# Will this change to a Trainium2 kernel pass its check?

The kernel runs 4 model parts in a row (falcon, t5enc, olmo, t5dec) on the 8 cores of one Trainium2 chip. It is written with Tile and Bass and kept as a source tree under src/, which a build step joins into one file. The check builds it, runs it in the instruction-level simulator with the race detector on, and compares the outputs with a reference. The source before the change passes.

## The change

~~~diff
--- a/src/olmo/layer.py
+++ b/src/olmo/layer.py
@@ -25,7 +25,7 @@
     def __init__(self, program, ins, out):
         super().__init__(program, ins, out, PLAN)
         self.sc, self.pr, self.pn, self.pts, self.x2ps, self.yn = {}, {}, {}, {}, {}, {}
-        self.gu, self.fs, self.gu_fresh, self.ys = {}, {}, set(), []
+        self.w, self.gu, self.fs, self.gu_fresh, self.ys = {}, {}, {}, set(), []
     def load_tables(self):
         with self.nc.allow_non_contiguous_dma(reason="rows of 128 bytes"):
             self.stream(table_loads(self), together=True, name="olmo_tables")
@@ -43,8 +43,6 @@
     def qkv(self, x):
         self.xT, self.xown = [t.rearrange("p (k t) -> p k t", t=P) for t in x.tiles], x.own
         attention_tiles(self)
-        self.gate_up = gate_up_loads(self)
-        self.stream(self.gate_up[:GATE_UP_EARLY], in_flight=IN_FLIGHT, name="olmo_gate_up")
         self.nc.scalar.preload_act_table_set("natural_log_exp_and_others")
         q0 = self.bank(0, [P, CW], F32, "q0")
         project(self, q0, "w_q", 0)
@@ -65,6 +63,8 @@
     def attention(self, fill):
         fill(0, 7)
         qk_scales(self, 6)
+        self.gate_up = gate_up_loads(self)
+        self.stream(self.gate_up[:GATE_UP_EARLY], behind=self.ex.arrived["ssq"], name="olmo_gate_up")
         for i in range(NT):
             scale_keys(self, i)
         for i in range(NT):
--- a/src/olmo/plan.py
+++ b/src/olmo/plan.py
@@ -13,7 +13,7 @@
     "mix_all0": 32, "mix_all1": 36, "y_all0": 40, "y_all1": 44.125, "y_own0": 48.25, "y_own1": 48.78125, "ssq_all": 49.5,
     **{f"{name}{i}": 66 + 4 * i + n for n, name in enumerate(TABLES) for i in range(NT)},
     "wd0": 58, "wd1": 66, "wd2": 148, "wd3": 196,
-    "sel4": 90.78125,
+    "sel4": 202,
     "ang": 163.0625, "gq": 203.5, "gk": 204, "ga": 95, "gm": 95.5,
     "wo0": 91, "wo1": 81.75, "late": 96,
     **{f"w{name}{n}": at + 4 * j for n, at in enumerate((50, 58, 132, 140, 96, 104)) for j, name in enumerate("gu")},
@@ -25,7 +25,7 @@
 SLOTS = 7
 LATE_SLOTS = 2
 IN_FLIGHT = 4
-GATE_UP_EARLY = 4
+GATE_UP_EARLY = 2
 def name_slots(ex):
     for name in ("ssq", "mix0", "mix1", "y1"):
         ex.slot(name)
@@ -51,7 +51,7 @@
     angles = [Load(ang, by_tile(ins[m][:, :]), ang[:, j, :, :]) for j, m in enumerate(("cos", "sin"))]
     return [*gains, Load(s.tile("gm", [P, CW]), blocks), *angles]
 def qkv_loads(s):
-    s.w, loads = {}, []
+    loads = []
     for m in ("w_q", "w_k", "w_v"):
         src, s.w[m] = s.ins[m].rearrange("(r p i) n -> p r i n", p=P, i=2), {}
         for h in range(2):
--- a/src/schedule.py
+++ b/src/schedule.py
@@ -7,7 +7,7 @@
 from src.t5dec.layer import Decoder
 from src.t5enc.config import input_shard_spec as spec_t5enc
 from src.t5enc.layer import Encoder
-from src.t5enc.plan import LATE_SLOTS
+from src.t5enc.plan import FIRST_SLOTS, LATE_SLOTS
 LAYERS = {
     "falcon": (Falcon, spec_falcon),
     "t5enc": (Encoder, spec_t5enc),
@@ -50,13 +50,13 @@
             olmo.down_product(load_more=t5dec.load_more)
         with stage("olmo.final_rows"):
             x = olmo.final_rows(begin_next=t5dec.begin, load_more=t5dec.load_rest)
-    with t5dec.exchange(olmo.late_landings(), LATE_SLOTS_OLMO):
+    with t5dec.exchange([*olmo.late_landings(), *t5enc.first_landings()], LATE_SLOTS_OLMO + FIRST_SLOTS):
         with stage("olmo.late_rows"):
             olmo.late_rows(t5dec.ex)
         with stage("t5dec.self_attention"):
             t5dec.self_attention(x)
         with stage("t5dec.cross_attention"):
-            x2 = t5dec.cross_attention()
+            x2 = t5dec.cross_attention(t5enc.send_first)
         with stage("t5dec.feed_forward"):
             t5dec.feed_forward(x2)
 
--- a/src/t5dec/layer.py
+++ b/src/t5dec/layer.py
@@ -44,7 +44,8 @@
         self.stream(cross_loads(self), behind=self.ex.arrived[f"mem{OWN_TILES - 1}"], desc=BUSY, name="t5dec_cross")
         self.stream(hidden_loads(self, DOWN_AHEAD), desc=FREE, name="t5dec_up")
         self._project_self()
-    def cross_attention(self):
+    def cross_attention(self, send_first):
+        send_first(self.ex)
         self.ex.settle("shared")
         cross_attention(self)
         self.keep_warm(WARM_MIX2, 3)
--- a/src/t5dec/plan.py
+++ b/src/t5dec/plan.py
@@ -14,8 +14,9 @@
     "g_a_row": 84, "g_c_row": 84, "g_m_row": 84.5,
     "mix1_all": 0, "u1_all": 4, "mix2_all": 8, "u2_all": 12, "outg": 16, "hid_all": 74,
     "kT": 28, "hT": 40, "v": 44,
+    "co_sq": 92, "co_row": 92.5, "x2n": 93, "rsb3": 94, **{f"hid{n}": 94.25 + 0.25 * n for n in range(1, 5)}, "res": 95.5,
 }
-SHELVES = ((48, 58), (166, 172), (96, 104))
+SHELVES = ((48, 58), (166, 172))
 PLAN = Plan(PLACES, SHELVES, dict(units=(1, 0)))
 SLOTS = 3 + 4 + 1 + 5 + 4 + 1 + 2
 def landing_tiles(st):
--- a/src/t5enc/ffn.py
+++ b/src/t5enc/ffn.py
@@ -1,6 +1,6 @@
 from src.common.arena import flat
 from src.common.handover import rows_to_owners
-from src.common.hw import CW, P, tokens
+from src.common.hw import CW, ENG, N_CORES, P, tokens
 from src.common.order import let_sync_see
 from src.common.products import (
     accumulate, evacuate, gelu, onto_every, onto_halves, onto_tokens, plus, times, times_rows, transpose_blocks,
@@ -80,14 +80,20 @@
     transpose_blocks(e, turned, [out[:, m, :] for m in range(2)])
     evacuate(e, "act", rows[:].rearrange("t (q m) -> t m q", m=2), turned)
     rows_to_owners(e.ex, ("own", i), e.own_rows[:, i, :], rows[:], settle=group_of(i))
-    e.ex.to_rank0(("rows", i), rows_view(e, i), [(slice(0, CW), rows[:])], own=True, settle="rows")
 def store_out(e, i):
-    if i < HANDED:
-        e.arrive("out", i, [out_view(e, i)], hold=True)
     e.store(e.out[i * P : (i + 1) * P, :], flat(rows_view(e, i)))
-    if i == NT - 1:
-        return
-    seen = [rows_view(e, i)] + [out_view(e, i), hid_view(e, i)] * (i < HANDED)
+    if i < NT - 1:
+        let_sync_see(e, [rows_view(e, i)], one_by_one=True)
+def send_first_rows(e):
+    def store(lo, hi):
+        for i in range(HANDED):
+            dst = e.out[i * P : (i + 1) * P, :].rearrange("(r t) (b c) -> (t b) r c", r=N_CORES, b=N_CORES)
+            e.nc.sync.dma_start(dst, e.first_rows[:, :, i * CW : (i + 1) * CW])
+    pieces, engines = [(slice(0, HANDED * CW), flat(e.own_rows))], (ENG.Pool, ENG.SP)
+    e.ex.to_rank0("first", e.first_rows, pieces, store=store, own=True, settle="first", engines=engines)
+def await_out(e, i):
+    e.arrive("out", i, [out_view(e, i)], hold=True)
+    seen = [out_view(e, i), hid_view(e, i)]
     if i == 0:
         seen += [mix_view(e, n) for n in range(NT)] + [t[:] for t in (*e.xy, *e.ssq)]
     let_sync_see(e, seen, one_by_one=True)
--- a/src/t5enc/layer.py
+++ b/src/t5enc/layer.py
@@ -11,7 +11,9 @@
 from src.t5enc.config import (
     ATTENTION, DH, FEED_FORWARD, HANDED, HAND_OVER, LATE, LATE_ROWS, NF, NT, START,
 )
-from src.t5enc.ffn import down, ffn_unit, ffn_up, hand_out, send_hid, send_out, store_out
+from src.t5enc.ffn import (
+    await_out, down, ffn_unit, ffn_up, hand_out, send_first_rows, send_hid, send_out, store_out,
+)
 from src.t5enc.oproj import ffn_columns, ffn_row, ffn_stats, project_o, residual_t, send_xy
 from src.t5enc.plan import (
     O_BANK, PLAN, PT_BANKS, RINGS, SCRATCH, SLOTS, S_BANKS, ZONE, attention_tiles, bias_loads, down_loads,
@@ -79,6 +81,12 @@
     def store_late_rows(self):
         for i in range(HANDED, NT):
             store_out(self, i)
+    def first_landings(self):
+        return [self.tile("first_rows", [P, 8, HANDED * CW])]
+    def send_first(self, ex):
+        self.ex = ex
+        with self.nc.named_scope("t5enc.first_rows"):
+            send_first_rows(self)
     def _constants(self):
         nc = self.nc
         self.consts.make_late()
@@ -156,7 +164,7 @@
         def load(n):
             self.load_next[n](self.ex.arrived.get(("out", 1)))
         return {
-            "F": up, "G": unit, "Z": lambda i: send_hid(self, i), "D": dn, "W": lambda i: store_out(self, i), "L": load,
+            "F": up, "G": unit, "Z": lambda i: send_hid(self, i), "D": dn, "W": lambda i: await_out(self, i), "L": load,
             "I": load_down,
         }
 
--- a/src/t5enc/plan.py
+++ b/src/t5enc/plan.py
@@ -19,6 +19,7 @@
     "xyp0": 89, "xyp1": 89.5, "xyp2": 90, "sq0": 90.5, "sq1": 91, "sq2": 91.5,
     "w_o": 188, "v": 196, "xres": 199.0625, "own_rows": 204.5,
     **{f"hid{n}": 76 + 1.25 * n for n in range(N_SEND)}, **{f"outp{n}": 79.75 + 0.5 * n for n in range(N_OUT)},
+    "first_rows": 96,
     **{f"gu{n}": 81.75 + 0.5 * n for n in range(N_GU)}, **{f"gl{n}": 83.25 + 0.25 * n for n in range(N_GU)},
     **{f"rb2_{n}": 84 + 0.5 * n for n in range(2)}, **{f"sst{n}": 85 + 0.5 * n for n in range(2)},
 }
@@ -33,7 +34,8 @@
 SCRATCH = PT_O + N_PT * T * 2
 LATE_HID = (NT - 2, NT - 1)
 LATE_SLOTS = len(LATE_HID) + NT - HANDED + 3
-SLOTS = 3 * NT - len(LATE_HID) + len(SSQ_GROUPS) + 3 * HANDED + 3
+FIRST_SLOTS = 2
+SLOTS = 3 * NT - len(LATE_HID) + len(SSQ_GROUPS) + 2 * HANDED + 2
 def slots(landed):
     return flat(landed).rearrange("p (k t) -> p k t", t=P)
 def mix_view(e, i):
@@ -46,7 +48,7 @@
 def out_view(e, i):
     return view(e.scratch, OUT_O + 4096 * i, [8, CW])
 def rows_view(e, i):
-    return view(e.scratch, OUT_O + 4096 * (i if i >= HANDED else i + HANDED), [8, CW])
+    return view(e.scratch, OUT_O + 4096 * i, [8, CW])
 def ssq_group(i):
     return next(n for n, group in enumerate(SSQ_GROUPS) if i in group)
 def ssq_view(e, i):
~~~

## Review

The diff moves "sel4" to 202, drops (96, 104) from the SHELVES of t5dec, and places "first_rows" at 96. It also moves the start of the olmo gate_up stream. Which tiles does src/olmo/plan.py place near 202 and 96, and what do gate_up_loads and its early loads cover?

~~~text
$ cat -n src/olmo/plan.py | sed -n '1,80p'
1	from concourse import bass
2	from src.common.arena import Plan, flat, view
3	from src.common.constants import mark, zero_one
4	from src.common.hw import ALU, CW, D, F32, KD, N_CORES, P
5	from src.common.stream import Load, by_tile, on_all, weight
6	from src.olmo.config import F, FT, H, NT, T, YW
7	TABLES = ("ca_q", "sa_q", "ca_k", "sa_k")
8	PLACES = {
9	    "w_q0": 20, "w_q1": 24, "w_k0": 28, "w_k1": 188, "w_v0": 192, "w_v1": 196,
10	    "prob0": 20, "prob1": 21, "qh0": 23, "kh0": 23.5, "qh1": 24, "kh1": 24.5,
11	    "x2T": 20, **{f"hT{m}": 28 + m / 2 for m in range(FT)}, "yn0": 188, "yn1": 192,
12	    **{f"part{i}_{n}": 188 + 4 * i + n for i in range(NT) for n in range(4)},
13	    "mix_all0": 32, "mix_all1": 36, "y_all0": 40, "y_all1": 44.125, "y_own0": 48.25, "y_own1": 48.78125, "ssq_all": 49.5,
14	    **{f"{name}{i}": 66 + 4 * i + n for n, name in enumerate(TABLES) for i in range(NT)},
15	    "wd0": 58, "wd1": 66, "wd2": 148, "wd3": 196,
16	    "sel4": 90.78125,
17	    "ang": 163.0625, "gq": 203.5, "gk": 204, "ga": 95, "gm": 95.5,
18	    "wo0": 91, "wo1": 81.75, "late": 96,
19	    **{f"w{name}{n}": at + 4 * j for n, at in enumerate((50, 58, 132, 140, 96, 104)) for j, name in enumerate("gu")},
20	    "wg6": 116, "wu6": 156,
21	}
22	SHELVES = ((0, 20), (74, 76))
23	PLAN = Plan(PLACES, SHELVES)
24	BEHIND = {"y0": "ssq", "part0": "mix0", "part1": "mix1", "x": "ssq"}
25	SLOTS = 7
26	LATE_SLOTS = 2
27	IN_FLIGHT = 4
28	GATE_UP_EARLY = 4
29	def name_slots(ex):
30	    for name in ("ssq", "mix0", "mix1", "y1"):
31	        ex.slot(name)
32	    for name, before in BEHIND.items():
33	        ex.share(name, before)
34	def landing_tiles(s):
35	    s.lands(s.tile("ssq_all", [4 * N_CORES, P], F32))
36	    s.mix_all = s.lands(*s.numbered("mix_all", NT, [P, N_CORES, H, P]))
37	    s.y_all = s.lands(*s.numbered("y_all", NT, [P, N_CORES, YW], F32))
38	    s.y_own = s.lands(*s.numbered("y_own", NT, [P, YW], F32))
39	    s.part_all0 = view(flat(s.y_all[0]), 0, [N_CORES, CW])
40	    s.part_all1 = [view(flat(s.y_all[1]), 1024 * n, [512]) for n in range(4)]
41	    s.x_next, s.rows1 = flat(s.mix_all[0]), flat(s.mix_all[1], keep=2)
42	def attention_tiles(s):
43	    s.make(dict(stat=[4], rsc=[4]), F32)
44	    s.make(dict(qT=[H, T], kT=[H, T]))
45	    s.v, s.sm = s.numbered("v", NT, [P, CW]), s.numbered("sm", NT, [P, 8], F32)
46	    s.qr, s.kr = s.numbered("qr", NT, [P, CW], F32), s.numbered("kr", NT, [P, CW], F32)
47	def table_loads(s):
48	    ins, ang = s.ins, s.tile("ang", [P, 2, NT, 64])
49	    gains = [on_all(s.tile(name, [P, CW]), ins[m][:]) for name, m in (("gq", "g_qn"), ("gk", "g_kn"), ("ga", "g_a2"))]
50	    blocks = bass.AP(ins["g_m2"], 0, [[0, P // N_CORES], [CW, N_CORES], [1, CW]])
51	    angles = [Load(ang, by_tile(ins[m][:, :]), ang[:, j, :, :]) for j, m in enumerate(("cos", "sin"))]
52	    return [*gains, Load(s.tile("gm", [P, CW]), blocks), *angles]
53	def qkv_loads(s):
54	    s.w, loads = {}, []
55	    for m in ("w_q", "w_k", "w_v"):
56	        src, s.w[m] = s.ins[m].rearrange("(r p i) n -> p r i n", p=P, i=2), {}
57	        for h in range(2):
58	            t = s.tile(f"{m}{h}", [P, 4, 2, CW])
59	            loads.append(Load(t, src[:, 4 * h : 4 * h + 4, :, :]))
60	            s.w[m] |= {8 * h + 2 * r + i: t[:, r, i, :] for r in range(4) for i in range(2)}
61	    return loads
62	def o_loads(s):
63	    return [weight(s, f"wo{n}", [P, KD // 2, CW], "w_o", by_tile, cut) for n, cut in enumerate((slice(0, 8), slice(8, 16)))]
64	def gate_up_loads(s):
65	    s.wgu, s.wgu_tile, loads = {}, {}, []
66	    views = [s.ins[m].rearrange("(r p i) n -> p r i n", p=P, i=2) for m in ("w_gate", "w_up")]
67	    cuts = (0, 1, 2, 3, 4, 5, 6, 8)
68	    for lo, hi in zip(cuts, cuts[1:]):
69	        for j in range(2):
70	            t = s.tile(f"w{'gu'[j]}{lo}", [P, hi - lo, 2, F])
71	            loads.append(Load(t, views[j][:, lo:hi, :, :]))
72	            for r in range(lo, hi):
73	                s.wgu[j, r], s.wgu_tile[j, r] = t[:, r - lo, :, :], t
74	    return loads
75	def down_loads(s):
76	    s.wd = s.numbered("wd", 4, [P, 2, D])
77	    src = by_tile(s.ins["w_down"][:, :])
78	    return [Load(s.wd[q], src[:, 2 * q : 2 * q + 2, :]) for q in range(4)]
79	def make_matrices(s):
80	    each = [dict(base=-4 * r, pattern=[[-1, 4]], step=1) for r in range(N_CORES)]
~~~

Lines 15 and 16 place "wd3" at 196 and "sel4" at 90.78125; line 76 gives "wd3" the shape [P, 2, D]. Line 67 gives the cuts, and "wg1" lies at 58 by line 19, so the first four loads are wg0, wu0, wg1 and wu1. Where in src/olmo/layer.py, which the diff changes, do the gate_up streams start?

~~~text
$ cat -n src/olmo/layer.py | sed -n '1,80p'
1	from contextlib import contextmanager
2	from src.common.exchange import TO_OWNERS
3	from src.common.handover import Handed, rows_to_all
4	from src.common.hw import CW, F32, KD, P
5	from src.common.products import evacuate, keep_warm_in
6	from src.common.program import Layer
7	from src.olmo.attention import (
8	    exponents, heads_T, mix_heads, normalize, open_scores, probs_T, qk_scales, row_max, scale_keys, scale_queries,
9	    scores,
10	)
11	from src.olmo.config import NT, T
12	from src.olmo.ffn import down, down_late_last, finish_hidden, gate_up, gate_up_open
13	from src.olmo.final import (
14	    add_partials, fold_partials, norm_and_add, own_rows, rows_to_rank0, send_partials, square_rows,
15	)
16	from src.olmo.oproj import o_project, x_part, y_norm, y_parts
17	from src.olmo.plan import (
18	    GATE_UP_EARLY, IN_FLIGHT, PLAN, SLOTS, attention_tiles, down_loads, gate_up_loads, landing_tiles,
19	    make_late_matrices, make_matrices, name_slots, o_loads, qkv_loads, table_loads,
20	)
21	from src.olmo.qkv import (
22	    negated_sines, project, project_rotate, rope_tables, rotate, send_statistics, sum_squares,
23	)
24	class Olmo(Layer):
25	    def __init__(self, program, ins, out):
26	        super().__init__(program, ins, out, PLAN)
27	        self.sc, self.pr, self.pn, self.pts, self.x2ps, self.yn = {}, {}, {}, {}, {}, {}
28	        self.gu, self.fs, self.gu_fresh, self.ys = {}, {}, set(), []
29	    def load_tables(self):
30	        with self.nc.allow_non_contiguous_dma(reason="rows of 128 bytes"):
31	            self.stream(table_loads(self), together=True, name="olmo_tables")
32	    def early(self):
33	        def attention(behind):
34	            self.stream(qkv_loads(self), behind=behind, name="olmo_qkv")
35	        return attention, lambda _: make_matrices(self), lambda _: self.stream(o_loads(self), name="olmo_o")
36	    @contextmanager
37	    def exchange(self, also, slots):
38	        landing_tiles(self)
39	        self.lands(*also)
40	        with self.block(SLOTS + slots):
41	            name_slots(self.ex)
42	            yield
43	    def qkv(self, x):
44	        self.xT, self.xown = [t.rearrange("p (k t) -> p k t", t=P) for t in x.tiles], x.own
45	        attention_tiles(self)
46	        self.gate_up = gate_up_loads(self)
47	        self.stream(self.gate_up[:GATE_UP_EARLY], in_flight=IN_FLIGHT, name="olmo_gate_up")
48	        self.nc.scalar.preload_act_table_set("natural_log_exp_and_others")
49	        q0 = self.bank(0, [P, CW], F32, "q0")
50	        project(self, q0, "w_q", 0)
51	        negated_sines(self)
52	        v = self.vps = [self.bank(4 + i, [P, CW], F32, f"v{i}") for i in range(NT)]
53	        sum_squares(self, q0, 0, 0)
54	        for i in range(NT):
55	            rope_tables(self, i, "q", self.gq[:])
56	            rope_tables(self, i, "k", self.gk[:])
57	        rotate(self, q0, "q", 0, self.qr[0])
58	        project_rotate(self, 1, 0, 2)
59	        project_rotate(self, 0, 1, 1)
60	        project_rotate(self, 1, 1, 3)
61	        project(self, v[0], "w_v", 0, range(0, 4))
62	        send_statistics(self, 6)
63	        project(self, v[0], "w_v", 0, range(4, KD))
64	        evacuate(self, "act", self.v[0][:], v[0][:])
65	    def attention(self, fill):
66	        fill(0, 7)
67	        qk_scales(self, 6)
68	        for i in range(NT):
69	            scale_keys(self, i)
70	        for i in range(NT):
71	            scale_queries(self, i)
72	        open_scores(self, 0, (2, 3))
73	        project(self, self.vps[1], "w_v", 1, range(0, 5))
74	        heads_T(self, self.kh0, self.kT, 0, 0, "dve")
75	        heads_T(self, self.qh0, self.qT, 0, 1, "act")
76	        heads_T(self, self.kh1, self.kT, 1, 4, "dve")
77	        heads_T(self, self.qh1, self.qT, 1, 7, "act")
78	        scores(self, 0)
79	        open_scores(self, 1, (6, 0))
80	        scores(self, 1)
~~~

Lines 46 and 47 start the early gate_up loads in qkv. Where in lines 81 to 150 is the remainder of the gate_up list streamed, and what precedes the down loads that take "wd3"?

~~~text
$ cat -n src/olmo/layer.py | sed -n '81,150p'
81	        row_max(self, 0, 0)
82	        row_max(self, 0, 1)
83	        exponents(self, 0, 0)
84	        exponents(self, 0, 1)
85	        row_max(self, 1, 0)
86	        project(self, self.vps[1], "w_v", 1, range(5, 11))
87	        self.keep_warm(1, 1)
88	        normalize(self, 0, 0)
89	        normalize(self, 0, 1)
90	        exponents(self, 1, 0)
91	        row_max(self, 1, 1)
92	        exponents(self, 1, 1)
93	        probs_T(self, 0, (4, 1))
94	        mix_heads(self, 0, (2, 3))
95	        project(self, self.vps[1], "w_v", 1, range(11, KD))
96	        evacuate(self, "act", self.v[1][:], self.vps[1][:])
97	        self.tile("x2T", [P, KD, T])
98	        self.keep_warm(1, 0)
99	        normalize(self, 1, 0)
100	        normalize(self, 1, 1)
101	        probs_T(self, 1, (4, 5))
102	        mix_heads(self, 1, (6, 7))
103	        make_late_matrices(self)
104	    def output_projection(self, fill):
105	        x_part(self, 0, (0, 1))
106	        fill(1, 6)
107	        fill(2, 7)
108	        o_project(self, 0, (4, 5))
109	        o_project(self, 1, (4, 5))
110	        x_part(self, 1, (6, 7))
111	        fill(3, 5)
112	        fill(4, 5)
113	        loads = [*self.gate_up[GATE_UP_EARLY:], *down_loads(self)]
114	        self.stream(loads, behind=self.ex.arrived["y0"], in_flight=IN_FLIGHT, name="olmo_down")
115	        keep_warm_in(self, self.x2ps[1, 0][:], 3)
116	    def hidden(self, store_late, load_next):
117	        y_norm(self, 0)
118	        y_parts(self, 0, (2, 3))
119	        store_late()
120	        early, late = range(0, 4), range(4, 8)
121	        gate_up_open(self, early)
122	        gate_up(self, early, range(0, 2), slice(0, P))
123	        y_norm(self, 1)
124	        y_parts(self, 1, (4, 5))
125	        gate_up(self, early, range(0, 2), slice(P, T))
126	        gate_up_open(self, late)
127	        gate_up(self, late, range(0, 2))
128	        gate_up(self, range(0, 8), range(2, 14))
129	        load_next()
130	        self.nc.scalar.preload_act_table_set("silu_and_others")
131	        finish_hidden(self, range(14, KD))
132	        for i in range(NT):
133	            self.ex.broadcast("yown", self.y_own[i][:], self.ys[i][:], settle="part", **TO_OWNERS)
134	        self.ex.arrive("yown", self.y_own, hold=True)
135	    def down_product(self, load_more):
136	        self.nc.scalar.preload_act_table_set("natural_log_exp_and_others")
137	        self.tile("late", [P, 4, CW], F32)
138	        self.part = [self.tiles([f"part{i}_{n}" for n in range(4)], [P, 512]) for i in range(NT)]
139	        down_late_last(self, 0, (0, 1, 2), (0, 1, 2))
140	        for n in range(4):
141	            if n == 3:
142	                down(self, 0, n, (n,))
143	            send_partials(self, 0, n, "part0")
144	        load_more(self.ex.last_send)
145	        self.ex.arrive("part0", [self.part_all0])
146	        down(self, 1, 0, (5,))
147	        send_partials(self, 1, 0, "part1")
148	        own_rows(self, 4)
149	        down(self, 1, 1, (6,))
150	        send_partials(self, 1, 1, "part1")
~~~

Old lines 46 and 47 started four loads in qkv with in_flight; the change starts two in attention after qk_scales, behind arrived["ssq"] and without in_flight. Lines 113 and 114 then send twelve more gate_up loads and four down loads from one stream with IN_FLIGHT. Line 5 of src/olmo/plan.py imports Load from src/common/stream.py. How does stream order loads there, and what do behind and in_flight wait for?

~~~text
$ cat -n src/common/stream.py | sed -n '1,80p'
1	from src.common.hw import P
2	from src.common.order import hold_back
3	SEMS = 16
4	BUSY, FREE = 2048, 8192
5	class Load:
6	    def __init__(self, tile, src, out=None, queue="sync"):
7	        self.tile, self.src, self.out, self.queue = tile, src, tile[:] if out is None else out, queue
8	def by_partition(src):
9	    return src.rearrange("(p k) n -> p k n", p=P)
10	def by_tile(src):
11	    return src.rearrange("(k p) n -> p k n", p=P)
12	def weight(layer, name, shape, src, rows=by_partition, cut=None):
13	    whole = rows(layer.ins[src][:, :])
14	    return Load(layer.tile(name, shape), whole if cut is None else whole[:, cut, :])
15	def as_row(tile, src):
16	    return Load(tile, src.rearrange("(o c) -> o c", o=1))
17	def on_all(tile, src):
18	    return Load(tile, src.unsqueeze(0).broadcast_to((P, src.shape[0])))
19	class Section:
20	    def __init__(self, ins):
21	        self.ins = ins
22	class Stream:
23	    def __init__(self, tc):
24	        self.tc, self.nc, self.turn = tc, tc.nc, 0
25	        self.sems, self.seen = [tc.alloc_semaphore(f"stream{n}") for n in range(SEMS)], {}
26	    def _turns(self, loads, together):
27	        turns, count = [], {}
28	        for n in range(len(loads)):
29	            sem = self.sems[(self.turn + (0 if together else n)) % SEMS]
30	            count[sem.name] = count.get(sem.name, 0) + 16
31	            turns.append((sem, count[sem.name]))
32	        self.turn += 1 if together else len(loads)
33	        return [turns[-1]] * len(loads) if together else turns
34	    def __call__(self, loads, *, behind=None, in_flight=SEMS, desc=None, together=False, name="loads"):
35	        turns, done = self._turns(loads, together), {}
36	        for load, turn in zip(loads, turns):
37	            tile = load.tile.tensor.name
38	            assert self.seen.setdefault(tile, loads) is loads, f"{tile} is in two lists: its parts would load in turn"
39	            done.setdefault(turn, []).append(load.tile)
40	        with self.tc.tile_critical(done=done, name=name):
41	            section = self.tc.active_crit_inst
42	            for n, (load, (sem, _)) in enumerate(zip(loads, turns)):
43	                queue = getattr(self.nc, load.queue)
44	                if n >= in_flight and not together:
45	                    queue.wait_ge(*turns[n - in_flight])
46	                how = {} if desc is None else {"max_dma_last_dim": desc}
47	                queue.dma_start(out=load.out, in_=load.src, **how).then_inc(sem, 16)
48	        if behind is not None:
49	            hold_back(self.tc, section, behind, "leave the DMA engines to the exchange")
50	        return Section(section)
51	    def plain(self, queue, dst, src):
52	        return getattr(self.nc, queue).dma_start(dst, src)
~~~

Lines 40 to 47 issue a stream as one tile_critical section whose done map names all its tiles, and in_flight is a wait on an earlier load. Hazard: with GATE_UP_EARLY 2, wg1 (58) and wu1 (62) move into the section that also loads wd0 (58). Where in src/ are tile, numbered, tile_critical, hold_back, D, F and the gate_up readers defined?

~~~text
$ grep -rnE 'tile_critical|def (tile|tiles|numbered|hold_back|lands|make|gate_up|gate_up_open|down|finish_hidden|place|flat|view|fill)\b|^(D|F|FT|T|CW|KD|P|NT|N_CORES)\b.*=|sel4|wgu|seen_by|first_rows' src
src/common/arena.py:17:    def tile(self, name, shape, dtype, at, limit=TOP):
src/common/arena.py:52:    def tile(self, name, shape, dtype=BF, *, place=None, plus=0, bufs=1):
src/common/arena.py:69:def view(tile, offset, shape, dtype=BF):
src/common/arena.py:79:def flat(ap, keep=1):
src/common/sections.py:13:    with layer.tc.tile_critical(name=name, done=done):
src/common/sections.py:21:    with layer.tc.tile_critical(done=done):
src/common/stream.py:40:        with self.tc.tile_critical(done=done, name=name):
src/common/order.py:6:def hold_back(tc, inst, behind, reason):
src/common/program.py:37:    def tile(self, name, shape, dtype=BF, **where):
src/common/program.py:40:    def tiles(self, names, shape, dtype=BF):
src/common/program.py:42:    def numbered(self, name, n, shape, dtype=BF):
src/common/program.py:44:    def make(self, shapes, dtype=BF):
src/common/program.py:47:    def lands(self, *tiles):
src/common/hw.py:5:P = 128
src/common/hw.py:6:D = 2048
src/common/hw.py:7:KD = D // P
src/common/hw.py:8:N_CORES = 8
src/common/hw.py:9:CW = D // N_CORES
src/t5dec/config.py:2:T = 128
src/t5dec/plan.py:36:def gate_up(st, n):
src/t5dec/plan.py:40:def down(st, parts):
src/build.py:181:    def place(name):
src/olmo/config.py:2:T = 256
src/olmo/config.py:3:NT = T // P
src/olmo/config.py:6:F = 1024
src/olmo/config.py:7:FT = F // P
src/olmo/plan.py:16:    "sel4": 90.78125,
src/olmo/plan.py:65:    s.wgu, s.wgu_tile, loads = {}, {}, []
src/olmo/plan.py:73:                s.wgu[j, r], s.wgu_tile[j, r] = t[:, r - lo, :, :], t
src/olmo/plan.py:81:    zero_one(s, s.tile("sel4", [4 * N_CORES, 4], F32), *each)
src/olmo/attention.py:10:    sums_over_ranks(s, ps[:], s.ssq_all[:], s.sel4[:])
src/olmo/ffn.py:5:def gate_up_open(s, ms):
src/olmo/ffn.py:10:    return s.wgu[j, k // 2][:, k % 2, tokens(m)], s.x2T[:, k, cols]
src/olmo/ffn.py:11:def gate_up(s, ms, ks, cols=slice(0, T)):
src/olmo/ffn.py:18:def finish_hidden(s, ks):
src/olmo/ffn.py:21:    weights = list({id(s.wgu_tile[j, k // 2]): s.wgu_tile[j, k // 2] for k in ks for j in range(2)}.values())
src/olmo/ffn.py:38:def down(s, i, n, banks, part=None):
src/falcon/config.py:2:T, FF = 1024, 8192
src/falcon/layer.py:61:    def down(self):
src/falcon/constants.py:100:    def fill(pair, e):
(43 lines in all)
~~~

Hw.py line 6 gives D 2048 and olmo/config.py line 6 gives F 1024, so wd0 is 2 x 2048 x 2 bytes, 58 to 66, and wg1 and wu1, 2 x 1024 x 2 bytes each, fill 58 to 66 too. The tile_critical definition was not in src/. Where does lib/concourse define it?

~~~text
$ grep -rnE 'tile_critical|active_crit_inst' lib/concourse
(library or docs, not printed)
~~~

The earlier grep pointed to src/olmo/ffn.py lines 5 to 38 for the readers of the wgu tiles and for down. In which order do these lines read wg1, the later gate_up tiles and wd0?

~~~text
$ cat -n src/olmo/ffn.py | sed -n '1,65p'
1	from src.common.hw import ACTF, F32, KD, P, tokens
2	from src.common.products import evacuate, times
3	from src.common.sections import GATED, Steps, gated_section
4	from src.olmo.config import FT, T
5	def gate_up_open(s, ms):
6	    for m in ms:
7	        s.gu[m] = s.bank(m, [P, 2, T], F32, f"gu{m}")
8	        s.gu_fresh.add(m)
9	def gate_up_pair(s, m, j, k, cols=slice(0, T)):
10	    return s.wgu[j, k // 2][:, k % 2, tokens(m)], s.x2T[:, k, cols]
11	def gate_up(s, ms, ks, cols=slice(0, T)):
12	    for k in ks:
13	        for m in ms:
14	            for j in range(2):
15	                pair = [gate_up_pair(s, m, j, k, cols)]
16	                s.products(s.gu[m][:, j, cols], pair, first=m in s.gu_fresh, last=k == KD - 1, skip_group_check=True)
17	                s.gu_fresh.discard(m)
18	def finish_hidden(s, ks):
19	    nc, steps = s.nc, Steps(s.tc, "gate_up", [step for step in GATED if step != "scaled"])
20	    s.hT, sg = s.numbered("hT", FT, [P, T]), s.numbered("sg", 2, [P, T], F32)
21	    weights = list({id(s.wgu_tile[j, k // 2]): s.wgu_tile[j, k // 2] for k in ks for j in range(2)}.values())
22	    done = {steps.at("products", FT): [*weights, s.x2T], steps.at("gated", FT): []}
23	    done |= {steps.at("multiplied", m + 1): [s.hT[m], s.gu[m]] for m in range(FT)}
24	    done[steps.at("multiplied", FT)] += sg
25	    def products(m):
26	        for k in ks:
27	            for j in range(2):
28	                pair = [gate_up_pair(s, m, j, k)]
29	                last = s.products(s.gu[m][:, j, :], pair, first=False, last=k == KD - 1, skip_group_check=True)
30	        return last
31	    gated_section(
32	        s, steps, FT, done, products=products,
33	        gate=lambda m: nc.scalar.activation(sg[m % 2][:], s.gu[m][:, 0, :], ACTF.Silu),
34	        multiply=lambda m: times(s, s.hT[m][:], s.gu[m][:, 1, :], sg[m % 2][:]),
35	        buffers=2,
36	        last=lambda: steps.wait(nc.gpsimd, "products", 1),
37	    )
38	def down(s, i, n, banks, part=None):
39	    w = 512 // len(banks)
40	    for c in range(len(banks)) if part is None else (part,):
41	        ps = s.bank(banks[c], [P, w], F32, "dn")
42	        down_sum(s, ps, i, n * 512 + c * w, range(FT))
43	        down_copy(s, ps, i, n, c)
44	def down_sum(s, ps, i, lo, ks):
45	    w = lambda k: s.wd[k // 2][:, k % 2, lo : lo + ps.shape[1]]
46	    pairs = ((s.hT[k][:, tokens(i)], w(k)) for k in ks)
47	    s.products(ps[:], pairs, first=ks[0] == 0, last=ks[-1] == FT - 1)
48	def down_copy(s, ps, i, n, c=0):
49	    w = ps.shape[1]
50	    evacuate(s, "dve" if (n + c) % 2 else "act", s.part[i][n][:, c * w : (c + 1) * w], ps[:])
51	def down_late_last(s, i, ns, banks):
52	    ps = {n: s.bank(b, [P, 512], F32, "dn") for n, b in zip(ns, banks)}
53	    for ks in (range(0, 4), range(4, 6), range(6, FT)):
54	        for n in ns:
55	            down_sum(s, ps[n], i, n * 512, ks)
56	            if ks[-1] == FT - 1:
57	                down_copy(s, ps[n], i, n)
~~~

Ffn.py lines 10 to 16 and layer.py line 128 read wg1 and wu1 at k 2 and 3, traced after line 113 has made wd0 on the same bytes. The grep pointed to tile_rust.pyi line 849 for tile_critical. Does the section wait for the tiles of all its instructions at its start, or at each instruction, and can a later read release an earlier tile?

~~~text
$ cat -n lib/concourse/tile_rust.pyi | sed -n '845,920p'
(library or docs, not printed)
~~~

The earlier grep pointed to src/common/arena.py lines 17, 52 and 69 for tile and view. How does the arena turn the fixed offsets into tiles, and what does it do when wd0 is placed on wg1 and wu1 that still have readers to come?

~~~text
$ cat -n src/common/arena.py | sed -n '1,80p'
1	from src.common.hw import BF, F32, P, size_of, width
2	KB = 1024
3	SBUF_BYTES = 212_832
4	CONST_BYTES = 2_112
5	TOP = SBUF_BYTES - CONST_BYTES
6	BANKS, BANK_BYTES = 8, 2048
7	LINE = 32
8	def at_kb(kb):
9	    at = int(kb * KB)
10	    assert at == kb * KB and at % LINE == 0, kb
11	    return at
12	def lines(size):
13	    return -(-size // LINE) * LINE
14	class Arena:
15	    def __init__(self, sbuf, psum):
16	        self.sbuf, self.psum, self.rooms = sbuf, psum, []
17	    def tile(self, name, shape, dtype, at, limit=TOP):
18	        size = width(shape, dtype)
19	        assert 0 <= at and at + size <= limit, f"{name}: {at} + {size} is beyond {limit}"
20	        return self.sbuf.tile(list(shape), dtype, name=name, offset=at)
21	    def bank(self, index, shape=(P, 512), dtype=F32, name="bank"):
22	        assert 0 <= index and index * BANK_BYTES + width(shape, dtype) <= BANKS * BANK_BYTES, (name, index)
23	        return self.psum.tile(list(shape), dtype, name=name, offset=index * BANK_BYTES)
24	    def close(self):
25	        for room in self.rooms:
26	            stale = room.places.keys() - room.taken
27	            assert not stale, f"places that nobody took: {sorted(stale)}"
28	class Ring:
29	    def __init__(self, members):
30	        self.members, self.turn = list(members), -1
31	    def next(self):
32	        self.turn = (self.turn + 1) % len(self.members)
33	        return self.members[self.turn]
34	class Plan:
35	    def __init__(self, places, shelves=(), rings=None):
36	        self.places, self.shelves, self.rings = places, shelves, rings or {}
37	        for lo, hi in shelves:
38	            assert at_kb(lo) < at_kb(hi) <= TOP, (lo, hi)
39	class Room:
40	    def __init__(self, arena, plan):
41	        self.arena, self.plan, self.places = arena, plan, plan.places
42	        self.shelves = [[at_kb(lo), at_kb(hi)] for lo, hi in plan.shelves]
43	        self.rings = {name: Ring(banks) for name, banks in plan.rings.items()}
44	        self.shelved, self.turns, self.taken = {}, {}, set()
45	        arena.rooms.append(self)
46	    def _shelve(self, name, size):
47	        for shelf in self.shelves:
48	            if shelf[0] + size <= shelf[1]:
49	                shelf[0] += size
50	                return shelf[0] - size
51	        raise AssertionError(f"no shelf has {size} bytes for {name}: {self.shelves}")
52	    def tile(self, name, shape, dtype=BF, *, place=None, plus=0, bufs=1):
53	        size, key = lines(width(shape, dtype)), place or name
54	        self.taken.add(key)
55	        if key in self.places:
56	            at = at_kb(self.places[key]) + plus
57	            for lo, hi in self.plan.shelves:
58	                assert at + bufs * size <= at_kb(lo) or at >= at_kb(hi), f"{name} reaches into the shelf {lo}..{hi}"
59	        else:
60	            if key not in self.shelved:
61	                self.shelved[key] = self._shelve(key, bufs * size)
62	            at = self.shelved[key]
63	        if bufs > 1:
64	            at += self.turns.setdefault(key, Ring(range(bufs))).next() * size
65	        return self.arena.tile(name, shape, dtype, at)
66	    def bank(self, key, shape=(P, 512), dtype=F32, name=None):
67	        index = self.rings[key].next() if key in self.rings else key
68	        return self.arena.bank(index, shape, dtype, name or f"bank{index}")
69	def view(tile, offset, shape, dtype=BF):
70	    unit, size = size_of(tile.dtype), width([P, *shape], dtype)
71	    assert offset % unit == 0 and size % unit == 0, (offset, size)
72	    part = tile[:, offset // unit : (offset + size) // unit]
73	    if dtype != tile.dtype:
74	        part = part.bitcast(dtype)
75	    if len(shape) == 1:
76	        return part
77	    names = "abcd"[: len(shape)]
78	    return part.rearrange(f"p ({' '.join(names)}) -> p {' '.join(names)}", **dict(zip(names[1:], shape[1:])))
79	def flat(ap, keep=1):
80	    names = "abcdef"[: len(ap.shape)]
~~~

Arena.py line 20 passes each fixed offset to the pool, and no line there compares two tiles in time; the stub line 849 did not show when a section waits or what a later reader releases. Still open is the hazard of wg1, wu1 and wd0 in one section. What do the docs say on where a tile_critical section waits and on tiles that share an offset?

~~~text
$ grep -rnE 'tile_critical|critical section|the section('"'"'s)? |same (bytes|offset|memory)|offset=|overlap.*tile|release' docs
(library or docs, not printed)
~~~

The docs show that overlapping offsets get waits between tiles, and that a section's body gets none between its own instructions; the grep pointed to programming-models/02-tile.md lines 48 to 62 and 118 to 147. What exactly do lines 118 and after say on the wait at the start of a section, and on done, for wg1, wu1 and wd0 in one section?

~~~text
$ cat -n docs/trainium-docs/programming-models/02-tile.md | sed -n '114,165p'
(library or docs, not printed)
~~~

The same grep pointed to line 48 and line 62 on tiles whose offsets overlap. For which later uses does a tile's first write wait there, and what does Tile do when a tile is still read after another one is written on the same bytes?

~~~text
$ cat -n docs/trainium-docs/programming-models/02-tile.md | sed -n '44,68p'
(library or docs, not printed)
~~~

By the page on Tile, with done= an instruction of a body is held for earlier work on the tensors that it touches; the first write of a tile placed with offset= is held until the tiles written before it on its bytes are no longer used; and the build refuses an instruction whose read tile and written tile share bytes. Does the build accept the section "olmo_down", which now loads wg1, wu1 and wd0?

## Verdict

1. The change sets GATE_UP_EARLY to 2. By src/olmo/plan.py lines 67 to 71 the early stream keeps wg0 and wu0, and layer.py lines 113 and 114 put wg1 and wu1 into "olmo_down" with the down loads.
2. By plan.py lines 15, 19, 70 and 76, wg1 and wu1 (each 2 x 1024 x 2 bytes) lie at 58 and 62, and wd0 (2 x 2048 x 2 bytes) at 58 to 66, on both.
3. Before, wg1 and wu1 were written in the section of layer.py line 47. The section of line 114 could wait for their last reads, k 2 and 3 in line 128 (ffn.py lines 10 to 16).
4. Now stream.py lines 40 to 47 write wg1, wu1 and wd0 in one tile_critical section. The first write of wd0 needs the last reads of wg1 and wu1, and these need the same section's loads. in_flight orders loads, not reads.
5. If the scheduler takes the section as one instruction, as the hold_back on it suggests, it waits for itself and the build likely finds a deadlock. By the page on Tile, with done= an instruction of a body is held for earlier work on the tensors that it touches; a wait at each instruction instead is the weighed risk.
6. Still open, not read: sel4 at 202 against other tenants, first_rows at 96 against t5dec, the "first" slot counts, and arrived["ssq"]. They weigh less than step 4.

Forecast: deadlock.

## The check

~~~text
tile_stack_falcon_t5_olmo_t5dec_b.py: 49 modules, 3294 lines
E   concourse.bass_interp.DeadlockException: Deadlock detected!
E   Tile wd0_18563 (needed by I-24591, InstRemoteWaitInc from src/common/stream.py:40) is waiting for a slot of tag 'offset=59392 bytes=8192 bufs=1 align_bytes=32' of pool 'arena' (bufs=1); live tiles on the bytes of that tag's free slots: wg1_17030, wu1_17031.
E   If tiles on the same bytes must be live at the same time, give one of them other bytes, for example with offset= or a larger ring window.
Core 0 deadlocked waiting for tile slot wd0_18563 (space=SB, bytes=1048576, tag=Some("offset=59392 bytes=8192 bufs=1 align_bytes=32_arena_95")) in I-24591
(cores stuck: [0]; every core's waits and its program are in check.log)
1 failed
~~~

## Finding the cause

The build stopped: wd0 waits for a slot at offset 59392 whose live tiles are wg1_17030 and wu1_17031, at stream.py line 40, as the section of layer.py line 114 would do. Which lines of src/ use GATE_UP_EARLY and the gate_up lists?

~~~text
$ grep -rnE 'GATE_UP_EARLY|down_loads|late_landings|s\.late|first_landings|hold_back\(|\bHANDED =' src
src/schedule.py:38:    with olmo.exchange(t5enc.late_landings(), LATE_SLOTS):
src/schedule.py:53:    with t5dec.exchange([*olmo.late_landings(), *t5enc.first_landings()], LATE_SLOTS_OLMO + FIRST_SLOTS):
src/common/stream.py:49:            hold_back(self.tc, section, behind, "leave the DMA engines to the exchange")
src/common/order.py:6:def hold_back(tc, inst, behind, reason):
src/common/planner.py:77:                hold_back(self.tc, o.last.ins, o.pace.last, "pacing")
src/olmo/layer.py:18:    GATE_UP_EARLY, IN_FLIGHT, PLAN, SLOTS, attention_tiles, down_loads, gate_up_loads, landing_tiles,
src/olmo/layer.py:67:        self.stream(self.gate_up[:GATE_UP_EARLY], behind=self.ex.arrived["ssq"], name="olmo_gate_up")
src/olmo/layer.py:113:        loads = [*self.gate_up[GATE_UP_EARLY:], *down_loads(self)]
src/olmo/layer.py:175:    def late_landings(self):
src/olmo/final.py:26:        scaled_plus(s, s.late[:, i, :], view(s.y_own[i], 0, [CW]), ss[:, i : i + 1], s.xown[:, i, :])
src/olmo/final.py:30:    times(s, s.late[:, 2 + i, :], y, s.gm[:])
src/olmo/final.py:35:    scaled_plus(s, out, s.late[:, 2 + i, :], st[:, 1:2], s.late[:, i, :])
src/olmo/plan.py:28:GATE_UP_EARLY = 2
src/olmo/plan.py:75:def down_loads(s):
src/falcon/config.py:12:HANDED = 3
src/t5enc/config.py:10:HANDED = 2
src/t5enc/layer.py:19:    O_BANK, PLAN, PT_BANKS, RINGS, SCRATCH, SLOTS, S_BANKS, ZONE, attention_tiles, bias_loads, down_loads,
src/t5enc/layer.py:69:    def late_landings(self):
src/t5enc/layer.py:84:    def first_landings(self):
src/t5enc/layer.py:163:            self.stream(down_loads(self), behind=self.first_hidden, name="t5enc_down")
src/t5enc/plan.py:103:def down_loads(e):
~~~

The list shows GATE_UP_EARLY at work in src/olmo/layer.py lines 67 and 113. The message names I-24591 and the tiles wd0_18563, wg1_17030 and wu1_17031. Which lines of check.log tell what the other instructions around that section wait for?

~~~text
$ grep -rnE 'Deadlock|waiting for|needed by|wg1_17030|wu1_17031|live tiles' check.log
6:Core 0, ins I-24592, InstRemoteWaitInc from src/common/stream.py:40 deadlocked waiting for instruction I-24591, InstRemoteWaitInc from src/common/stream.py:40 to start in instruction I-24592
7:Core 0, ins I-24593, InstRemoteWaitInc from src/common/stream.py:40 deadlocked waiting for instruction I-24592, InstRemoteWaitInc from src/common/stream.py:40 to start in instruction I-24593
8:Core 0, ins I-24594, InstRemoteWaitInc from src/common/stream.py:40 deadlocked waiting for instruction I-24593, InstRemoteWaitInc from src/common/stream.py:40 to start in instruction I-24594
9:Core 0, ins I-24595, InstNoOp from src/common/stream.py:40 deadlocked waiting for instruction I-24594, InstRemoteWaitInc from src/common/stream.py:40 to start in instruction I-24595
10:Core 0, ins I-24595, InstNoOp from src/common/stream.py:40 deadlocked waiting for instruction I-24591, InstRemoteWaitInc from src/common/stream.py:40 to start in instruction I-24595
11:Core 0, ins I-24595, InstNoOp from src/common/stream.py:40 deadlocked waiting for instruction I-24593, InstRemoteWaitInc from src/common/stream.py:40 to start in instruction I-24595
12:Core 0, ins I-24595, InstNoOp from src/common/stream.py:40 deadlocked waiting for instruction I-24592, InstRemoteWaitInc from src/common/stream.py:40 to start in instruction I-24595
13:Core 0, ins I-18568, BassTileCriticalSection from src/common/stream.py:40 deadlocked waiting for instruction I-24594, InstRemoteWaitInc from src/common/stream.py:40 to start in instruction I-18568
14:Core 0, ins I-18568, BassTileCriticalSection from src/common/stream.py:40 deadlocked waiting for instruction I-24591, InstRemoteWaitInc from src/common/stream.py:40 to start in instruction I-18568
15:Core 0, ins I-18568, BassTileCriticalSection from src/common/stream.py:40 deadlocked waiting for instruction I-24593, InstRemoteWaitInc from src/common/stream.py:40 to start in instruction I-18568
16:Core 0, ins I-18568, BassTileCriticalSection from src/common/stream.py:40 deadlocked waiting for instruction I-24595, InstNoOp from src/common/stream.py:40 to start in instruction I-18568
17:Core 0, ins I-18568, BassTileCriticalSection from src/common/stream.py:40 deadlocked waiting for instruction I-24592, InstRemoteWaitInc from src/common/stream.py:40 to start in instruction I-18568
18:Core 0, ins I-18597, InstRemoteWaitInc from src/common/stream.py:40 deadlocked waiting for instruction I-18568, BassTileCriticalSection from src/common/stream.py:40 to start in instruction I-18597
19:Core 0, ins I-18598, InstRemoteWaitInc from src/common/stream.py:40 deadlocked waiting for instruction I-18568, BassTileCriticalSection from src/common/stream.py:40 to start in instruction I-18598
20:Core 0, ins I-18598, InstRemoteWaitInc from src/common/stream.py:40 deadlocked waiting for instruction I-18597, InstRemoteWaitInc from src/common/stream.py:40 to start in instruction I-18598
[cut]
~~~

Layer.py line 113 is where the twelve later wg and wu tiles and the four wd tiles are joined into one list, and check.log line 14 shows the section I-18568 waiting for I-24591, which needs wd0, to start. Does another line of src/ depend on the section names olmo_down and olmo_gate_up, or on the stream's return value?

~~~text
$ grep -rnE 'olmo_down|olmo_gate_up|self\.gate_up\b|\.pace\b|= self\.stream\(' src
src/common/planner.py:20:        self.seq, self.end, self.engine, self.last, self.pace = seq, None, None, None, pace
src/common/planner.py:76:            if o.pace:
src/common/planner.py:77:                hold_back(self.tc, o.last.ins, o.pace.last, "pacing")
src/olmo/layer.py:66:        self.gate_up = gate_up_loads(self)
src/olmo/layer.py:67:        self.stream(self.gate_up[:GATE_UP_EARLY], behind=self.ex.arrived["ssq"], name="olmo_gate_up")
src/olmo/layer.py:113:        loads = [*self.gate_up[GATE_UP_EARLY:], *down_loads(self)]
src/olmo/layer.py:114:        self.stream(loads, behind=self.ex.arrived["y0"], in_flight=IN_FLIGHT, name="olmo_down")
~~~

The grep showed no other line of src/ that names these two sections, and none that holds "= self.stream(". With GATE_UP_EARLY 2, line 113 joins twelve gate_up loads with four down loads. Does a section of its own for the down loads let wg1 and wu1 be read before wd0 takes their bytes?

The message names wd0, which needs 8192 bytes at offset 59392 (58 KB), where wg1 and wu1 are live. GATE_UP_EARLY = 2 in src/olmo/plan.py line 28 leaves wg1 and wu1 out of the early stream, so src/olmo/layer.py lines 113 and 114 load them in the section that also loads wd0. check.log line 14 shows that section, I-18568, waiting until I-24591 starts, which waits for the slot of wd0. The slot frees after the last reads of wg1 and wu1, at k 2 and 3 in line 128, and those reads need the loads inside the same section. With 4 early loads, wg1 and wu1 came from an earlier section, so their readers could be scheduled first.

~~~diff
--- a/src/olmo/layer.py
+++ b/src/olmo/layer.py
@@ -110,8 +110,9 @@
         x_part(self, 1, (6, 7))
         fill(3, 5)
         fill(4, 5)
-        loads = [*self.gate_up[GATE_UP_EARLY:], *down_loads(self)]
-        self.stream(loads, behind=self.ex.arrived["y0"], in_flight=IN_FLIGHT, name="olmo_down")
+        late, y0 = self.gate_up[GATE_UP_EARLY:], self.ex.arrived["y0"]
+        self.stream(late, behind=y0, in_flight=IN_FLIGHT, name="olmo_gate_up_late")
+        self.stream(down_loads(self), behind=y0, in_flight=IN_FLIGHT, name="olmo_down")
         keep_warm_in(self, self.x2ps[1, 0][:], 3)
     def hidden(self, store_late, load_next):
         y_norm(self, 0)
~~~

The build likely passes the slot of wd0, because the section with wg1 and wu1 can start without it and the section of the down loads follows their last reads. The check then likely passes; sel4 at 202 and first_rows at 96 were not followed to their neighbours and remain the risk.

~~~text
tile_stack_falcon_t5_olmo_t5dec_b.py: 49 modules, 3295 lines
Relative error of output 0 in the simulator: 4.741e-03
Relative error of output 1 in the simulator: 6.352e-03
Relative error of output 2 in the simulator: 7.202e-03
Relative error of output 3 in the simulator: 8.168e-03
1 passed
~~~

## Why

With GATE_UP_EARLY = 2 in src/olmo/plan.py, the failed version of src/olmo/layer.py loaded wg1 and wu1 (at 58 and 62 KB) in the section "olmo_down", which also loads wd0 (58 to 66 KB). Tile's scheduler stopped the build: wd0 waits for a slot while wg1 and wu1 are live on its bytes, and check.log line 14 shows the section I-18568 waiting for I-24591, which needs wd0. The last reads of wg1 and wu1, in line 128, need loads of that same section. Giving the down loads their own section, with GATE_UP_EARLY still 2, passed, which bears this out. What failed was loading wg1 and wu1 in one section with wd0; what held, before the change and in the version that passed, was loading them in a section traced before wd0's.

Read before the verdict: src/olmo/plan.py:1-80, src/olmo/layer.py:1-80, src/olmo/layer.py:81-150, src/common/stream.py:1-80, src/olmo/ffn.py:1-65, lib/concourse/tile_rust.pyi:845-920, src/common/arena.py:1-80, docs/trainium-docs/programming-models/02-tile.md:114-165, docs/trainium-docs/programming-models/02-tile.md:44-68.
